# Will this change to a Trainium2 kernel pass its check?

The kernel runs 3 model parts in a row (qformer, siglip, santa) on the 8 cores of one Trainium2 chip. It is written with Tile and Bass and kept as a source tree under src/, which a build step joins into one file. The check builds it, runs it in the instruction-level simulator with the race detector on, and compares the outputs with a reference. The source before the change passes.

## The change

~~~diff
--- a/src/common/exchange.py
+++ b/src/common/exchange.py
@@ -23,9 +23,19 @@
                 self.cc.remote_dma(dst, src, remote_sem=self.slots[name], **route)
             total = len(sends) * bin(route["dma_engine_mask"]).count("1")
         self.cc.wait_inc(self.slots[name], total, acquire=list(self.posts[name]))
+    def to_half(self, name, sends):
+        slot = self.slots[name]
+        for arm in self.kit.tc.SwitchCoreId([mybir.EngineType.Pool], n=NODE):
+            rank = arm.logical % CORES
+            for other in range(rank % 2, CORES, 2):
+                for dst, src in sends(rank // 2):
+                    self.cc.remote_dma(dst, src, remote_sem=slot, **self.route(arm.logical, arm.logical - rank + other))
+            arrivals = [(len(sends(o // 2)), self.route(o, rank)["dma_engine_mask"]) for o in range(rank % 2, CORES, 2)]
+            total = sum(n * bin(mask).count("1") for n, mask in arrivals)
+            self.cc.wait_inc(slot, total, acquire=list(self.posts[name]))
     def to_first(self, name, sends):
         slot = self.slots[name]
-        masks = {rank: self.route(8 * 0 + rank, 0)["dma_engine_mask"] for rank in range(CORES)}
+        masks = {rank: self.route(rank, 0)["dma_engine_mask"] for rank in range(CORES)}
         for arm in self.kit.tc.SwitchCoreId([mybir.EngineType.Pool], n=NODE):
             rank = arm.logical % CORES
             for dst, src in sends(rank):
--- a/src/common/stream.py
+++ b/src/common/stream.py
@@ -21,6 +21,9 @@
                         s.wait("sp", (line, s.count[line]))
                     marks.append(s.mark(line, kit.sp.dma_start(dst, src), 16))
                 s.keep(marks, tensor)
+    def pause(self, gate):
+        with section(self.kit, "pause"):
+            self.kit.sp.wait_ge(self.kit.lines.gate, gate)
 def small(s, line, queue, loads):
     for _, dst, src in loads:
         mark = s.mark(line, s.engines[queue].dma_start(dst, src), 16)
--- a/src/qformer/close.py
+++ b/src/qformer/close.py
@@ -27,13 +27,13 @@
     for h in range(2):
         marks.append(copy(s, "dve", plan.mixT[h * 64 : (h + 1) * 64, 4:6, :], thirds[:, here, h, :, :].squeeze(1)))
     return marks
-def project(s, plan, banks, w, picked):
+def project(s, plan, banks, mix, w, picked=None):
     marks = []
     for i, at in enumerate(CHUNKS):
         out = s.kit.f32(banks[i])[:, : c.CHUNK]
-        pairs = [(plan.mixT[:, t, :], w[:, t, at]) for t in range(K)]
-        chain(s, out, pairs[:4], [picked[0]], start=False, stop=False)
-        marks.append(chain(s, out, pairs[4:], picked[1:], start=False))
+        pairs = [(mix[:, t, :], w[:, t, at]) for t in range(K)]
+        chain(s, out, pairs[:4], picked[:1] if picked else (), start=False, stop=False)
+        marks.append(chain(s, out, pairs[4:], picked[1:] if picked else (), start=False))
     return marks
 def norm(s, plan, banks, turn_banks, projected, out, columns, fill=None):
     kit, stats = s.kit, plan.stats.view(2, 128)
--- a/src/qformer/fold.py
+++ b/src/qformer/fold.py
@@ -1,4 +1,3 @@
-from src.common.matmul import copy, flips
 from src.common.norm import normalize, statistics
 from src.qformer import config as c
 from src.qformer.close import CHUNKS
@@ -16,13 +15,9 @@
     for i, at in enumerate(CHUNKS):
         done.append(s.op("dve", [centred[i], root], call, plan.y0[:, at], plan.rows[:, at], stats.rs, plan.b_m[:, at], alu.mult, alu.add))
     return marks[0], done
-def hand_over(s, plan, bank, eps, rows):
+def hand_over(s, plan, eps, rows):
     first, second = plan.y0[:, CHUNKS[0]], plan.y0[:, CHUNKS[1]]
     stats = plan.stats.view(3, 32)
     root, _ = statistics(s, stats, [first, second, first], eps, [[rows[0]], [rows[1]], []])
-    ready = normalize(s, "dve", stats, plan.xn0[:, :], plan.y0[:, :], [root])
-    out = s.kit.bf16(bank)[:, : c.TILES * 32]
-    moves = [(out[:, t * 32 : (t + 1) * 32], plan.xn0[:, t * 128 : (t + 1) * 128]) for t in range(c.TILES)]
-    flipped = flips(s, moves, [ready])
-    return copy(s, "dve", plan.xn0T[:, :], out, [flipped])
+    return normalize(s, "dve", stats, plan.xn0[:, :], plan.y0[:, :], [root])
 
--- a/src/qformer/layer.py
+++ b/src/qformer/layer.py
@@ -52,7 +52,7 @@
         close.residual(s, plan, rows, plan.b_o, rows=plan.x)
         picked = close.pick(s, plan, plan.all1_a, plan.all1_b)
         gate = s.gate(picked[0])
-        projected = close.project(s, plan, rows, plan.w_o, picked)
+        projected = close.project(s, plan, rows, plan.mixT, plan.w_o, picked)
         evacs = []
         def fill():
             evacs.extend(source.values(s, plan, m, bank, engine) for m, bank, engine in ((0, 4, "act"), (2, 5, "dve")))
@@ -69,6 +69,9 @@
         s.rest(plan.norm_a, *plan.stats.tensors, *kit.consts.close)
     stream.batch("w_v of siglip", gate)
     wires.swap("values", source.value_swap(plan))
+def to_half(plan):
+    third = lambda g: slice(g % 2 * 64, g % 2 * 64 + 64)
+    return lambda g: [(plan.mixT2[:, g, :], plan.mix2_a[:, :]), (plan.mixT2[third(g), 4 + g // 2, :], plan.mix2_b[:, :])]
 def cross_attention(kit, plan, wires):
     with section(kit, "cross_attention") as s:
         s.op("pool", (), kit.pool.tensor_copy, plan.norm_c[:, :, :], plan.norm_c16[:, :, :])
@@ -96,7 +99,7 @@
         s.banks([turned[2]], 4)
         s.rest(plan.x1T, plan.w_cq, plan.cq_a, plan.cq_b, plan.ck_a, plan.ck_b, plan.cv, plan.cp, plan.cpT)
         s.rest(plan.b_cq, plan.b_cv, plan.norm_c, plan.norm_c16, *plan.soft.tensors, kit.consts.eye, kit.consts.zeros, kit.consts.spill)
-    wires.post("mix2", [gather(plan.all2_a[:, :, :], plan.mix2_a[:, :], ROWS), gather(plan.all2_b[:, :, :], plan.mix2_b[:, :], ROWS)])
+    wires.to_half("mix2", to_half(plan))
 def feed_forward(kit, plan, wires, stream, pack):
     consts = kit.consts
     with section(kit, "feed_forward") as s:
@@ -106,9 +109,8 @@
         sums, banks = (4, 7), (5, 6, 0, 1, 2, 3)
         mlp.start(s, plan, sums)
         warm(s, 12, 3)
-        picked = close.pick(s, plan, plan.all2_a, plan.all2_b)
-        gate = s.gate(picked[0])
-        projected = close.project(s, plan, rows, plan.w_co, picked)
+        projected = close.project(s, plan, rows, plan.mixT2, plan.w_co)
+        gate = s.gate(projected[0])
         normed = close.norm(s, plan, rows, (2, 3), projected, plan.x2T, plan.norm_c, lambda: warm(s, 14, 5))
         hid = [mlp.up(s, plan, pack, 0, banks[0], normed), mlp.up(s, plan, pack, 1, banks[1])]
         mlp.residual(s, plan, sums)
@@ -123,7 +125,7 @@
         s.banks([out[0]], 4)
         s.banks([out[1]], 7)
         s.banks([hid[5]], 5, 6, 0, 1, 3)
-        s.rest(plan.x1T, plan.x2T, plan.all2_a, plan.all2_b, plan.mixT, plan.xn, plan.w_co, plan.w_up, plan.w_down, plan.hid)
+        s.rest(plan.x1T, plan.x2T, plan.mixT2, plan.xn, plan.w_co, plan.w_up, plan.w_down, plan.hid)
         s.rest(plan.b_co, plan.b_down, pack.cols, plan.norm_c, *plan.stats.tensors, *consts.close, *consts.quarter)
         s.rest(consts.zeros, consts.spill)
         s.banks([hid[5]], 2)
@@ -135,15 +137,16 @@
         warm(s, 10, 0)
         summed, rows = fold.rows(s, plan, (5, 6))
         gate = s.gate(summed)
-        warm(s, 16, 1)
-        done = fold.hand_over(s, plan, 0, after.EPS, rows)
+        warm(s, 20, 1)
+        done = fold.hand_over(s, plan, after.EPS, rows)
         s.keep(rows, plan.y0)
-        s.keep([done], plan.xn0T)
+        s.keep([done], plan.xn0)
         s.banks([done], 0, 1, 5, 6)
-        s.rest(plan.parts, plan.rows, plan.y0, plan.xn0, plan.g_m, plan.b_m, *plan.stats.tensors[:4])
-        s.rest(consts.fold, consts.eye, consts.power, consts.zeros)
+        s.rest(plan.parts, plan.rows, plan.y0, plan.g_m, plan.b_m, *plan.stats.tensors[:4])
+        s.rest(consts.fold, consts.power, consts.zeros)
     stream.batch("w_down b of siglip", gate)
-    wires.post("xn0", [gather(plan.all_xn0T[:, :, :], plan.xn0T[:, :], ROWS)])
+    wires.post("xn0", [gather(plan.all_xn0[:, :, :], plan.xn0[:, :], "R (t r) n -> S (R r) t n", t=2)])
+def rows_out(kit, plan, wires):
     wires.post("y0", [gather(plan.all_y0[:, :, :], plan.y0[:, :], "R (t r) n -> S (R r) t n", t=2)])
 def output(kit, plan):
     rows = kit.outs[0][:, :].rearrange("(t p) n -> p t n", t=2)
--- a/src/qformer/plan.py
+++ b/src/qformer/plan.py
@@ -56,7 +56,7 @@
                 "cq_b": bf(64, c.HALF),
             },
         ).values()
-        self.rows, self.xn0 = lay("act", {"rows0": ([32, c.DIM], F32), "xn0": bf(32, c.DIM)}, at=12288).values()
+        (self.rows,) = lay("act", {"rows0": ([32, c.DIM], F32)}, at=12288).values()
         self.wire(kit)
         self.vectors(kit)
     def wire(self, kit):
@@ -70,12 +70,11 @@
                 "all1_b": bf(64, 8, c.HALF),
                 "mix2_a": bf(128, c.HALF),
                 "mix2_b": bf(64, c.HALF),
-                "all2_a": bf(128, 8, c.HALF),
-                "all2_b": bf(64, 8, c.HALF),
+                "mixT2": bf(128, c.TILES, c.HALF),
                 "part": bf(128, c.DIM),
                 "parts": bf(128, c.DIM),
-                "xn0T": bf(128, c.TILES * 32),
-                "all_xn0T": bf(128, 8, c.TILES * 32),
+                "xn0": bf(32, c.DIM),
+                "all_xn0": bf(128, 2, c.DIM),
                 "y0": bf(32, c.DIM),
                 "all_y0": bf(128, 2, c.DIM),
             },
@@ -87,10 +86,9 @@
             "keys": [self.ck_a[:, 1, :], self.ck_b[:, 1, :]],
             "values": [self.cv[:, 4:8, :]],
             "mix1": [self.all1_a[:, :, :], self.all1_b[:, :, :]],
-            "mix2": [self.all2_a[:, :, :], self.all2_b[:, :, :]],
+            "mix2": [self.mixT2[:, :, :]],
             "parts": [self.parts[:, :]],
-            "xn0": [self.all_xn0T[:, :, :]],
-            "y0": [self.all_y0[:, :, :]],
+            "xn0": [self.all_xn0[:, :, :]],
         }
     def vectors(self, kit):
         row = lambda n: ([1, n], BF16)
--- a/src/santa/attention.py
+++ b/src/santa/attention.py
@@ -15,17 +15,20 @@
         marks.append(copy(s, engine, plan.kT[:, 3 * n : 3 * n + 3, : c.PAST], bank, [done]))
     return marks
 def spread(s, plan):
-    kit = s.kit
-    arrived = plan.q_in[:, :, :].rearrange("p R (h m i) -> p i m R h", h=2, i=2)
+    kit, thin = s.kit, c.THIN
+    part = lambda at: plan.received[:, :, c.COLS + at : c.COLS + at + thin]
+    row = copy(s, "act", plan.k_row[:, :].rearrange("p (R n) -> p R n", R=8), part(0))
+    values = part(thin).unsqueeze(1).to_broadcast([c.BLOCK, c.BLOCK, 8, thin])
+    v_out = copy(s, "pool", plan.v[NEW, :, 2, :].rearrange("p b (R n) -> p b R n", R=8), values)
+    heads = kit.bf16(3)[:, : c.HEADS * c.BLOCK]
+    cuts = [(heads[:, g * c.BLOCK : (g + 1) * c.BLOCK], plan.received[:, g // 2, g % 2 * 128 : g % 2 * 128 + 128]) for g in range(16)]
+    flipped = flips(s, cuts)
+    turned = kit.bf16(4)[:, : c.BLOCK]
+    key = flips(s, [(turned, plan.k_row[:, :])], [row])
+    by_pair = heads.rearrange("p (g m i) -> p i m g", g=c.HEADS, i=2)
     for i in range(2):
-        out = plan.q[:, i::2, 16 * i : 16 * i + 16].rearrange("p m (R h) -> p m R h", h=2)
-        q_out = copy(s, "dve", out, arrived[:, i, :, :, :])
-    row = copy(s, "dve", plan.k_row[:, :].rearrange("p (R n) -> p R n", R=8), plan.kv_in[:, :, : c.THIN])
-    turned = kit.bf16(4)[:, : c.BLOCK]
-    flipped = flips(s, [(turned, plan.k_row[:, :])], [row])
-    k_out = copy(s, "dve", plan.kT[:, :, c.PAST :], turned.unsqueeze(1).to_broadcast([128, c.BLOCK, c.BLOCK]), [flipped])
-    values = plan.kv_in[:, :, c.THIN :].unsqueeze(1).to_broadcast([c.BLOCK, c.BLOCK, 8, c.THIN])
-    v_out = copy(s, "pool", plan.v[NEW, :, 2, :].rearrange("p b (R n) -> p b R n", R=8), values)
+        q_out = copy(s, "dve", plan.q[:, i::2, 16 * i : 16 * i + 16], by_pair[:, i, :, :], [flipped], scale=c.SCALE)
+    k_out = copy(s, "dve", plan.kT[:, :, c.PAST :], turned.unsqueeze(1).to_broadcast([128, c.BLOCK, c.BLOCK]), [key])
     return q_out, k_out, v_out
 def scores(s, plan, spread_marks):
     kit, marks = s.kit, []
--- a/src/santa/layer.py
+++ b/src/santa/layer.py
@@ -10,31 +10,30 @@
         warm(s, 6, 4)
         project.start(s, plan)
         arrived = project.arrive(s, plan, received)
-        q_out, kv_out = project.project(s, plan, arrived)
-        s.keep([q_out], plan.q_out)
-        s.keep([kv_out], plan.kv_out)
+        sent = project.project(s, plan, arrived)
+        s.keep([sent], plan.sent)
         s.keep([blank], plan.q)
         s.banks(keys, 0, 1)
-        s.banks([q_out], 2, 4)
-        s.banks([kv_out], 3)
-        s.rest(received, plan.hT, plan.w_q, plan.w_kv, plan.b_kv, plan.k, plan.kT, plan.pack.cols)
+        s.banks([sent], 2, 4, 5, 6)
+        s.rest(received, plan.hT, plan.w, plan.b, plan.k, plan.kT, plan.pack.cols)
         s.rest(kit.consts.eye, kit.consts.ones, kit.consts.zeros)
-    wires.post("q", [scatter(plan.q_in[:, :, :], plan.q_out[:, :, :], "R p S n -> S p R n")])
-    wires.post("kv", [scatter(plan.kv_in[:, :, :], plan.kv_out[:, :], "R (S b) n -> S b R n")])
+    wires.post("qkv", [scatter(plan.received[:, :, :], plan.sent[:, :], "R (S b) n -> S b R n")])
 def attend(kit, plan, wires):
     with section(kit, "santa_attention") as s:
         warm(s, 10, 7)
         *ready, values = attention.spread(s, plan)
+        gate = s.gate(values)
         scored = attention.scores(s, plan, ready)
         warm(s, 8, 0)
         exps, last, mixed = attention.attend(s, plan, scored, values)
         s.keep([mixed], plan.mix)
-        s.banks([mixed], 0, 4)
+        s.banks([mixed], 0, 3, 4)
         s.banks([exps[1]], 5, 6)
         s.banks([last], 7)
-        s.rest(plan.q_in, plan.kv_in, plan.q, plan.k_row, plan.kT, plan.v, plan.p, plan.pT, plan.own, plan.far)
+        s.rest(plan.received, plan.q, plan.k_row, plan.kT, plan.v, plan.p, plan.pT, plan.own, plan.far)
         s.rest(*plan.soft.tensors, kit.consts.eye, kit.consts.zeros)
     wires.post("mix", [gather(plan.all_mix[:, :, :], plan.mix[:, :], ROWS)])
+    return gate
 def finish(kit, plan, wires, x):
     with section(kit, "santa_close") as s:
         close.residual(s, plan, x)
--- a/src/santa/loads.py
+++ b/src/santa/loads.py
@@ -7,16 +7,18 @@
         tile = lambda j, n: past[:, 0, j * 128 : j * 128 + n, :].rearrange("b s e -> s b e")
         parts = [(dst[:, :, j, :], tile(j, 128)) for j in range(2)]
         yield f"{name} of santa", dst, [*parts, (dst[0:64, :, 2, :], tile(2, 64))]
-    yield by_rows("w_q of santa", plan.w_q, ins["santa_w_q"])
-    rows = lambda name: ins["santa_" + name].rearrange("(k p) n -> p k n", p=128)
-    parts = [(plan.w_kv[:, :, i * c.THIN : (i + 1) * c.THIN], rows(name)) for i, name in enumerate(("w_k", "w_v"))]
-    yield "w_kv of santa", plan.w_kv, parts
+    parts, at = [], 0
+    for name in ("w_q", "w_k", "w_v"):
+        src = ins["santa_" + name].rearrange("(k p) n -> p k n", p=128)
+        parts.append((plan.w[:, :, at : at + src.shape[2]], src))
+        at += src.shape[2]
+    yield "w_qkv of santa", plan.w, parts
     yield by_rows("w_o of santa", plan.w_o, ins["santa_w_o"])
 def late_vectors(kit, plan):
     ins, pack = kit.ins, plan.pack
-    for name in ("g_a", "b_a", "b_q"):
+    for name in ("g_a", "b_a"):
         yield from pack.load_flat(name + " of santa", ins["santa_" + name])
     yield row(plan.b_o, ins["santa_b_o"])
-    for i, name in enumerate(("b_k", "b_v")):
-        yield row(plan.b_kv, ins["santa_" + name], at=i * c.THIN)
+    for name, at in (("b_q", 0), ("b_k", c.COLS), ("b_v", c.COLS + c.THIN)):
+        yield row(plan.b, ins["santa_" + name], at=at)
 
--- a/src/santa/plan.py
+++ b/src/santa/plan.py
@@ -6,7 +6,7 @@
         bf = lambda *shape: (list(shape), BF16)
         lay = kit.line_up
         for name, tensor in {
-            **lay("a4", {"t_w_q": bf(128, c.TILES, c.COLS), "t_w_kv": bf(128, c.TILES, 2 * c.THIN)}),
+            **lay("a4", {"t_w": bf(128, c.TILES, c.COLS + 2 * c.THIN)}),
             **lay("a3", {"t_k": bf(128, c.BLOCK, 3, 128), "t_v": bf(128, c.BLOCK, 3, 128)}),
             **lay("act", {"t_kT": bf(128, c.BLOCK, c.KEYS), "t_w_o": bf(128, c.TILES, c.COLS)}),
             **lay("kv", {"t_hT": bf(128, c.TILES, c.ROWS), "t_q": bf(128, c.BLOCK, 32), "k_row": bf(c.BLOCK, 128)}),
@@ -14,10 +14,8 @@
             **lay(
                 "wire",
                 {
-                    "t_q_out": bf(128, 8, 24),
-                    "t_q_in": bf(128, 8, 24),
-                    "t_kv_out": bf(c.ROWS, 2 * c.THIN),
-                    "t_kv_in": bf(c.BLOCK, 8, 2 * c.THIN),
+                    "t_sent": bf(c.ROWS, c.COLS + 2 * c.THIN),
+                    "received": bf(c.BLOCK, 8, c.COLS + 2 * c.THIN),
                     "t_mix": bf(128, c.HEADS * c.BLOCK),
                     "t_all_mix": bf(128, 8, c.HEADS * c.BLOCK),
                     "t_y2": bf(c.ROWS, c.COLS),
@@ -28,14 +26,14 @@
         }.items():
             setattr(self, name.removeprefix("t_"), tensor)
         self.pack = pack
-        rows = {"b_kv": bf(1, 2 * c.THIN), "t_b_o": bf(1, c.COLS)}
+        rows = {"t_b": bf(1, c.COLS + 2 * c.THIN), "t_b_o": bf(1, c.COLS)}
         rows |= {"own": bf(2, 32), "far": bf(2, 6, c.BLOCK), "own32": ([2, 32], F32), "far32": ([2, 6, c.BLOCK], F32)}
-        self.b_kv, self.b_o, self.own, self.far, self.own32, self.far32 = lay("vec", rows, vec_at).values()
-        self.soft = Soft(kit, "sa", "vec", vec_at + 1344, 128, 2)
-    def posts(self):
+        self.b, self.b_o, self.own, self.far, self.own32, self.far32 = lay("vec", rows, vec_at).values()
+        self.soft = Soft(kit, "sa", "vec", vec_at + 1856, 128, 2)
+    def posts(self, before):
         return {
-            "q": [self.q_in[:, :, :]],
-            "kv": [self.kv_in[:, :, :]],
+            "y1": [before.all_y1[:, :, :, :]],
+            "qkv": [self.received[:, :, :]],
             "mix": [self.all_mix[:, :, :]],
             "y2": [self.all_y2[:, :, :]],
         }
--- a/src/santa/project.py
+++ b/src/santa/project.py
@@ -1,27 +1,25 @@
-from src.common.matmul import add_col, affine_col, chain, copy
+from src.common.matmul import affine_col, chain, copy, flips
 from src.santa import config as c
+BANKS = (4, 5, 6)
+ORDER = (0, 3, 1, 2, 4, 9, 10, 5, 11, 6, 12, 7, 8, 13, 15, 14)
+def start(s, plan):
+    out, n = s.kit.f32(2)[: c.ROWS, : c.COLS + 2 * c.THIN], c.ROWS
+    s.op("pe", (), s.kit.pe.matmul, out, s.kit.consts.ones[:, :n], plan.b[:, :], start=True, stop=False)
 def arrive(s, plan, received):
-    grouped = received[:, 0:6, :].rearrange("p R (k r) -> p k R r", k=c.ONCE_TILES)
-    marks = []
-    for t in range(c.TILES):
-        engine = ("dve", "act", "dve", "pool")[t % 4]
-        out = plan.hT[:, t, :].rearrange("p (R r) -> p R r", r=16)
+    kit, marks = s.kit, {}
+    spot = lambda t: kit.bf16(BANKS[t // 3])[:, t % 3 * 128 : t % 3 * 128 + c.ROWS]
+    rows = slice(0, c.ROWS)
+    flipped = [
+        flips(s, [(spot(t), received[rows, t * 128 : (t + 1) * 128]) for t in range(3 * n, 3 * n + 3)]) for n in range(3)
+    ]
+    for t in ORDER:
+        once = t % c.ONCE_TILES
         cols = plan.pack.col("g_a of santa", t), plan.pack.col("b_a of santa", t)
-        marks.append(affine_col(s, engine, out, grouped[:, t % c.ONCE_TILES, :, :], *cols))
+        engine = ("dve", "act", "dve")[once // 3]
+        marks[t] = affine_col(s, engine, plan.hT[:, t, :], spot(once), *cols, [flipped[once // 3]])
     return marks
-def start(s, plan):
-    out = s.kit.f32(3)[: c.ROWS, : 2 * c.THIN]
-    s.op("pe", (), s.kit.pe.matmul, out, s.kit.consts.ones[:, : c.ROWS], plan.b_kv[:, :], start=True, stop=False)
 def project(s, plan, arrived):
-    kit = s.kit
-    q, kv = kit.f32(2), kit.f32(3)[: c.ROWS, : 2 * c.THIN]
-    for h in range(c.OWN):
-        cols, at = slice(h * c.HEAD, (h + 1) * c.HEAD), slice(h * c.ROWS, (h + 1) * c.ROWS)
-        q_done = chain(s, q[:, at], [(plan.w_q[:, t, cols], plan.hT[:, t, :]) for t in range(c.TILES)], each=arrived)
-    kv_done = chain(s, kv, [(plan.hT[:, t, :], plan.w_kv[:, t, :]) for t in range(c.TILES)], start=False)
-    for h in range(c.OWN):
-        at = q[:, h * c.ROWS : (h + 1) * c.ROWS].rearrange("p (s b) -> p s b", b=c.BLOCK)
-        out = plan.q_out[:, :, h * c.BLOCK : (h + 1) * c.BLOCK]
-        q_out = add_col(s, "dve", out, at, plan.pack.col("b_q of santa", h), [q_done], scale=c.SCALE)
-    return q_out, copy(s, "act", plan.kv_out[:, :], kv, [kv_done])
+    out = s.kit.f32(2)[: c.ROWS, : c.COLS + 2 * c.THIN]
+    done = chain(s, out, [(plan.hT[:, t, :], plan.w[:, t, :]) for t in ORDER], start=False, each=[arrived[t] for t in ORDER])
+    return copy(s, "dve", plan.sent[:, :], out, [done])
 
--- a/src/schedule.py
+++ b/src/schedule.py
@@ -32,7 +32,7 @@
         stream = Stream(kit, loads)
         wires = Exchange(kit, one.posts())
         start(kit, one, two, three)
-        stream.batch("w_cq")
+        stream.batch("w_o")
         qformer.self_attention(kit, one, wires)
         qformer.source_keys(kit, one, wires)
         qformer.first_close(kit, one, wires, stream)
@@ -40,16 +40,19 @@
         qformer.feed_forward(kit, one, wires, stream, two.pack)
         qformer.hand_over(kit, one, wires, stream)
         wires.close()
+        wires = Exchange(kit, two.posts(one))
+        qformer.rows_out(kit, one, wires)
+        siglip.attend(kit, two, wires, stream, one.all_xn0)
         qformer.output(kit, one)
-        wires = Exchange(kit, two.posts())
-        siglip.attend(kit, two, wires, stream, one.all_xn0T)
         siglip.feed_forward(kit, two, wires, stream, one.all_y0)
         siglip.hand_over(kit, two, wires, three)
         wires.close()
+        wires = Exchange(kit, three.posts(two))
+        siglip.rows_out(kit, two, wires)
+        santa.columns(kit, three, wires, two.all_xn3)
+        gate = santa.attend(kit, three, wires)
+        stream.pause(gate)
         siglip.output(kit, two)
-        wires = Exchange(kit, three.posts())
-        santa.columns(kit, three, wires, two.all_xn3T)
-        santa.attend(kit, three, wires)
         santa.finish(kit, three, wires, two.x2_cols)
         wires.close()
         santa.output(kit, three)
--- a/src/siglip/attention.py
+++ b/src/siglip/attention.py
@@ -4,13 +4,16 @@
 DIMS = slice(0, c.HEAD)
 UNITS = [(h, i) for h in range(c.HEADS) for i in range(2)]
 def arrive(s, plan, received):
-    grouped = received[:, :, :].rearrange("p R (k t r) -> p k t R r", k=c.ONCE_TILES, t=2)
-    marks = []
+    kit, flipped, marks = s.kit, [], []
+    banks = (0, 5, 6, 7, 3, 4)
+    for t, bank in enumerate(banks):
+        spots = kit.bf16(bank)[:, 0:256]
+        cut = slice(t * 128, (t + 1) * 128)
+        flipped.append(flips(s, [(spots[:, i * 128 : (i + 1) * 128], received[:, i, cut]) for i in range(2)]))
     for t in range(c.TILES):
-        engine = ("dve", "act")[t % 2]
-        out = plan.hT[:, t, :].rearrange("p (t R r) -> p t R r", t=2, r=16)
+        once, engine = t % c.ONCE_TILES, ("dve", "act")[t % 2]
         cols = plan.pack.col("g_a", t), plan.pack.col("b_a", t)
-        marks.append(affine_col(s, engine, out, grouped[:, t % c.ONCE_TILES, :, :, :], *cols))
+        marks.append(affine_col(s, engine, plan.hT[:, t, :], kit.bf16(banks[once])[:, 0:256], *cols, [flipped[once]]))
     return marks
 def project(s, plan, arrived):
     kit, pack = s.kit, plan.pack
@@ -22,7 +25,7 @@
     q_out = [add_col(s, "dve", plan.q[:, h, :], q[:, h * 256 : (h + 1) * 256], pack.col("b_q", h, DIMS), [q_done], c.SCALE) for h in range(2)]
     k_out = []
     for h, engine in enumerate(("act", "dve")):
-        done = chain(s, k[h], pairs(plan.w_k, h))
+        done = chain(s, k[h], pairs(plan.w_k, h), arrived[-2:])
         k_out.append(add_col(s, engine, plan.k[:, h, :], k[h], pack.col("b_k", h, DIMS), [done]))
     rows = lambda i: [(plan.hT[:, t, i * 128 : (i + 1) * 128], plan.w_v[:, t, :]) for t in range(c.TILES)]
     chain(s, v[:, 0 : c.COLS], rows(0))
--- a/src/siglip/config.py
+++ b/src/siglip/config.py
@@ -21,7 +21,6 @@
     "b_v thin": 1,
     "b_up": 6,
     **dict.fromkeys(("g_a of santa", "b_a of santa"), 16),
-    "b_q of santa": 2,
 }
 def hidden(m):
     return min(128, HIDDEN - m * 128)
--- a/src/siglip/fold.py
+++ b/src/siglip/fold.py
@@ -1,4 +1,4 @@
-from src.common.matmul import copy, flips
+from src.common.matmul import copy
 from src.common.norm import finish_statistics, normalize
 from src.siglip import config as c
 from src.siglip.close import CHUNKS
@@ -13,7 +13,7 @@
 def widen(s, plan, rows):
     copy(s, "pool", plan.y1_wide[:, : c.DIM], plan.y1[0:16, :], rows)
     return copy(s, "pool", plan.y1_wide[:, c.DIM :], plan.y1[0:16, :TWICE])
-def hand_over(s, plan, bank, eps, rows):
+def hand_over(s, plan, eps, rows):
     kit, stats = s.kit, plan.stats.view(5, 16)
     st, cuts = stats.st, (0, 448, TWICE, c.DIM)
     for i in range(3):
@@ -21,9 +21,5 @@
         seen = s.op("dve", rows, kit.dve.bn_stats, entry, chunk)
     again = s.op("dve", [seen], kit.dve.tensor_copy, st[:, 0:12], st[:, 12:24])
     root = finish_statistics(s, stats, eps, again)
-    ready = normalize(s, "dve", stats, plan.xnt[:, :], plan.y1[0:16, :], [root])
-    out = kit.bf16(bank)[:, : c.TILES * 16]
-    moves = [(out[:, t * 16 : (t + 1) * 16], plan.xnt[:, t * 128 : (t + 1) * 128]) for t in range(c.TILES)]
-    flipped = flips(s, moves, [ready])
-    return copy(s, "dve", plan.xn3T[:, :], out, [flipped])
+    return normalize(s, "dve", stats, plan.xn3[:, :], plan.y1[0:16, :], [root])
 
--- a/src/siglip/layer.py
+++ b/src/siglip/layer.py
@@ -59,18 +59,19 @@
         keys = keys_ahead.past_keys(s, next_plan, (0, 1), (6, 7), "act")
         rows = fold.rows(s, plan, (3, 4, 2))
         warm(s, 16, 0)
-        done = fold.hand_over(s, plan, 5, after.EPS, rows)
+        done = fold.hand_over(s, plan, after.EPS, rows)
         wide = fold.widen(s, plan, rows)
-        s.keep([done], plan.xn3T)
+        s.keep([done], plan.xn3)
         s.keep(rows, plan.y1)
         s.keep([wide], plan.y1_wide)
         s.banks(rows, 3, 4, 2)
-        s.banks([done], 5, 0)
+        s.banks([done], 0)
         s.banks(keys, 6, 7)
-        s.rest(plan.parts, plan.y1, plan.xnt, next_plan.k, next_plan.kT, *plan.stats.tensors[:4])
+        s.rest(plan.parts, plan.y1, next_plan.k, next_plan.kT, *plan.stats.tensors[:4])
         s.rest(kit.consts.fold, kit.consts.eye, kit.consts.power, kit.consts.zeros)
-    wires.post("xn3", [gather(plan.all_xn3T[:, :, :], plan.xn3T[:, :], "R p n -> S p R n")])
+    wires.post("xn3", [gather(plan.all_xn3[:, :], plan.xn3[:, :], "R r n -> S (R r) n")])
     wires.post("cols3", [scatter(plan.x2_cols[:, :], plan.y1_wide[:, :], "R r (S n) -> S (R r) n")])
+def rows_out(kit, plan, wires):
     wires.post("y1", [gather(plan.all_y1[:, :, :, :], plan.y1[:, :], "R (t r) n -> S t R r n", t=2)])
 def output(kit, plan):
     kit.sp.dma_start(kit.outs[1][:, :], plan.all_y1[:, :, :, :].rearrange("t R r n -> (t R r) n"))
--- a/src/siglip/plan.py
+++ b/src/siglip/plan.py
@@ -24,10 +24,10 @@
                 },
             ),
             **lay("kv", {"s_xn": bf(128, c.DIM), "hmT": bf(128, c.TILES, c.HALF), "s_hid": bf(128, c.HIDDEN_TILES, c.HALF)}),
-            **lay("row", {"x": bf(128, c.ONCE), "x1": bf(128, c.DIM), "s_xnt": bf(16, c.DIM)}),
+            **lay("row", {"x": bf(128, c.ONCE), "x1": bf(128, c.DIM)}),
             **lay("wire", {"s_mix_a": bf(128, 8, c.HALF), "s_mix_b": bf(64, 8, c.HALF), "s_all_a": bf(128, 8, c.HALF),
                            "s_all_b": bf(128, c.HALF), "s_part": bf(128, c.DIM), "s_parts": bf(128, c.DIM)}, at=20352),
-            **lay("wire", {"xn3T": bf(128, c.TILES * 16), "all_xn3T": bf(128, 8, c.TILES * 16), "x2_cols": bf(128, 256),
+            **lay("wire", {"xn3": bf(16, c.DIM), "all_xn3": bf(128, c.DIM), "x2_cols": bf(128, 256),
                            "y1_wide": bf(16, 2048), "y1": bf(32, c.DIM)}),
         }.items():
             setattr(self, name.removeprefix("s_"), tensor)
@@ -39,12 +39,12 @@
         self.soft = Soft(kit, "ss", "vec", at, 128, 4)
         self.stats = Stats(kit, "sn", "vec", at + Soft.size(4), 128, 6)
         self.end = at + Soft.size(4) + Stats.size(6)
-    def posts(self):
+    def posts(self, before):
         return {
+            "y0": [before.all_y0[:, :, :]],
             "mix3": [self.all_a[:, :, :], self.all_b[:, :]],
             "parts3": [self.parts[:, :]],
-            "xn3": [self.all_xn3T[:, :, :]],
+            "xn3": [self.all_xn3[:, :]],
             "cols3": [self.x2_cols[:, :]],
-            "y1": [self.all_y1[:, :, :, :]],
         }
 
~~~

## Review

The diff swaps stream.batch("w_cq") for stream.batch("w_o") in src/schedule.py, adds Stream.pause, moves the gate of feed_forward and adds one in santa attend. Which lines across src name batch, gate, pause or the loads w_o and w_cq, and so set the order in which weights are streamed?

~~~text
$ grep -rnE 'batch\(|gate|pause|w_cq|"w_o|by_rows|first\(' src
src/schedule.py:35:        stream.batch("w_cq")
src/common/stream.py:5:    def batch(self, until, gate=None):
src/common/stream.py:8:            if gate is not None:
src/common/stream.py:9:                kit.sp.wait_ge(kit.lines.gate, gate)
src/common/stream.py:28:def by_rows(name, tensor, src):
src/common/order.py:9:        self.gate, self.opened = tc.alloc_semaphore("gate"), 0
src/common/order.py:30:    def gate(self, *marks):
src/common/order.py:33:        self.kit.pool.nop().then_inc(lines.gate, 1)
src/common/exchange.py:26:    def to_first(self, name, sends):
src/common/softmax.py:15:    return s.op("dve", after, s.kit.dve.tensor_reduce, soft.nb[rows, cols], scores, X, ALU.max, negate=True)
src/qformer/cross.py:9:        done = chain(s, at, [(plan.w_cq[:, t, cols], plan.x1T[:, t, :]) for t in range(c.TILES)])
src/qformer/cross.py:30:        top = s.op("dve", [scored[2 * h + i]], kit.dve.tensor_reduce, nb[:, at + i : at + i + 1], halves[i], kit.X, kit.ALU.max, negate=True)
src/qformer/layer.py:54:        gate = s.gate(picked[0])
src/qformer/layer.py:70:    stream.batch("w_v of siglip", gate)
src/qformer/layer.py:97:        s.rest(plan.x1T, plan.w_cq, plan.cq_a, plan.cq_b, plan.ck_a, plan.ck_b, plan.cv, plan.cp, plan.cpT)
src/qformer/layer.py:110:        gate = s.gate(picked[0])
src/qformer/layer.py:130:    stream.batch("w_down a of siglip", gate)
src/qformer/layer.py:137:        gate = s.gate(summed)
src/qformer/layer.py:145:    stream.batch("w_down b of siglip", gate)
src/qformer/plan.py:38:                "w_o": bf(128, c.TILES, c.DIM),
src/qformer/plan.py:46:        self.w_cq, self.mixT, self.xn, self.x1T, self.x2T, self.hid, self.cq_a, self.cq_b = lay(
src/qformer/plan.py:49:                "w_cq": bf(128, c.TILES, c.COLS),
src/qformer/loads.py:1:from src.common.stream import by_blocks, by_rows, row
src/qformer/loads.py:16:    yield "w_o", plan.w_o, mix_rows(plan.w_o, ins["qformer_w_o"])
src/qformer/loads.py:18:    yield load(by_blocks, "w_cq")
src/qformer/loads.py:21:    yield load(by_rows, "w_down")
src/santa/layer.py:46:    wires.to_first("y2", lambda rank: [(plan.all_y2[:, rank, :], plan.y2[:, :])])
src/santa/loads.py:1:from src.common.stream import by_rows, row
src/santa/loads.py:10:    yield by_rows("w_q of santa", plan.w_q, ins["santa_w_q"])
src/santa/loads.py:14:    yield by_rows("w_o of santa", plan.w_o, ins["santa_w_o"])
src/siglip/layer.py:12:        gate = s.gate(arrived[0])
src/siglip/layer.py:25:    stream.batch("w_o of siglip", gate)
src/siglip/layer.py:37:        gate = s.gate(projected[0])
src/siglip/layer.py:55:    stream.batch("w_o of santa", gate)
src/siglip/loads.py:1:from src.common.stream import by_rows, row
src/siglip/loads.py:6:        yield by_rows(f"{name} of siglip", getattr(plan, name), ins["siglip_" + name])
src/siglip/loads.py:7:    yield by_rows("w_up of siglip", plan.w_up, ins["siglip_w_up"])
src/siglip/loads.py:12:    yield "w_o of siglip", plan.w_o, mix_rows(plan.w_o, ins["siglip_w_o"])
~~~

The grep showed that src/schedule.py:35 streams the first batch up to w_cq, that src/qformer/loads.py:16 yields w_o before w_cq at line 18, and that src/qformer/layer.py:70 starts the next batch behind a gate. What do batch and its mark and keep calls in src/common/stream.py do with the gate, the queue and the waits?

~~~text
$ cat -n src/common/stream.py | sed -n '1,60p'
1	from src.common.order import RING, section
2	class Stream:
3	    def __init__(self, kit, loads):
4	        self.kit, self.todo, self.turn = kit, list(loads), 0
5	    def batch(self, until, gate=None):
6	        kit = self.kit
7	        with section(kit, "stream") as s:
8	            if gate is not None:
9	                kit.sp.wait_ge(kit.lines.gate, gate)
10	            name = None
11	            while name != until:
12	                name, tensor, parts = self.todo.pop(0)
13	                if name.startswith("vec"):
14	                    small(s, name, "sp", parts)
15	                    continue
16	                marks = []
17	                for dst, src in parts:
18	                    line = f"load{self.turn % RING}"
19	                    self.turn += 1
20	                    if s.count.get(line):
21	                        s.wait("sp", (line, s.count[line]))
22	                    marks.append(s.mark(line, kit.sp.dma_start(dst, src), 16))
23	                s.keep(marks, tensor)
24	def small(s, line, queue, loads):
25	    for _, dst, src in loads:
26	        mark = s.mark(line, s.engines[queue].dma_start(dst, src), 16)
27	    s.keep([mark], *{id(tensor): tensor for tensor, _, _ in loads}.values())
28	def by_rows(name, tensor, src):
29	    return name, tensor, [(tensor[:, :, :], src.rearrange("(k p) n -> p k n", p=128))]
30	def by_blocks(name, tensor, src):
31	    return name, tensor, [(tensor[:, :, :], src.rearrange("(p k) n -> p k n", p=128))]
32	def row(tensor, src, at=0):
33	    rows, n = tensor.shape[0], src.shape[0]
34	    src = src.unsqueeze(0)
35	    return tensor, tensor[:, at : at + n], src if rows == 1 else src.to_broadcast([rows, n])
~~~

The grep showed src/qformer/loads.py:16-21 holding w_o, w_cq and w_down in this order. Which loads lie between w_o and w_cq, and which would move behind the gate of src/qformer/layer.py:70 when the first batch ends at w_o?

~~~text
$ cat -n src/qformer/loads.py | sed -n '1,60p'
1	from src.common.stream import by_blocks, by_rows, row
2	from src.qformer import config as c
3	def early_vectors(kit, plan):
4	    ins = kit.ins
5	    rows = lambda *names: [row(getattr(plan, name), ins["qformer_" + name]) for name in names]
6	    cols = [part for name in ("b_v", "b_ck") for part in head_columns(getattr(plan, name), ins["qformer_" + name])]
7	    return rows("b_q", "b_k"), [*cols, *rows("b_o"), *columns(ins, plan.norm_a16, "a")]
8	def source(kit, plan):
9	    ins = kit.ins
10	    load = lambda order, name: order(name, getattr(plan, name), ins["qformer_" + name])
11	    mem = ins["qformer_mem"]
12	    yield "x", plan.xs, [(plan.xs[:, :, :], ins["qformer_x"].rearrange("(i p) n -> p i n", p=128))]
13	    yield from (load(by_blocks, name) for name in ("w_k", "w_q", "w_v"))
14	    yield "mem", plan.mem, [(plan.mem[:, i, :], mem[i * 128 : (i + 1) * 128, :]) for i in range(4)]
15	    yield load(by_blocks, "w_ck")
16	    yield "w_o", plan.w_o, mix_rows(plan.w_o, ins["qformer_w_o"])
17	    yield load(by_blocks, "w_cv")
18	    yield load(by_blocks, "w_cq")
19	    yield "w_co", plan.w_co, mix_rows(plan.w_co, ins["qformer_w_co"])
20	    yield load(by_blocks, "w_up")
21	    yield load(by_rows, "w_down")
22	def middle_vectors(kit, plan):
23	    for name in ("b_cq", "b_cv"):
24	        yield from head_columns(getattr(plan, name), kit.ins["qformer_" + name])
25	def late_vectors(kit, plan, pack):
26	    ins = kit.ins
27	    yield from pack.load_flat("b_up", ins["qformer_b_up"])
28	    for name in ("b_co", "b_down", "g_m", "b_m"):
29	        yield row(getattr(plan, name), ins["qformer_" + name])
30	    yield from columns(ins, plan.norm_c16, "c")
31	def head_columns(tensor, src):
32	    return [(tensor, tensor[:, 0:1], src[0:128].unsqueeze(1)), (tensor, tensor[0:64, 1:2], src[128:192].unsqueeze(1))]
33	def columns(ins, tensor, name):
34	    for i, kind in enumerate("gb"):
35	        yield tensor, tensor[:, i, :], ins[f"qformer_{kind}_{name}"].rearrange("(p k) -> p k", p=128)
36	def mix_rows(dst, src):
37	    grouped = src.rearrange("(g j) n -> j g n", j=c.COLS)
38	    pairs = src.rearrange("(j h r) n -> h r j n", h=2, r=c.COLS)
39	    return [
40	        (dst[:, 0:4, :], grouped[0:128, :, :]),
41	        (dst[0:64, 4:6, :], pairs[0, 128:192, :, :]),
42	        (dst[64:128, 4:6, :], pairs[1, 128:192, :, :]),
43	    ]
~~~

src/qformer/loads.py:16-18 showed w_cv and w_cq behind w_o, so stream.batch("w_o") in src/schedule.py leaves both for the gated batch. Which lines read or place w_cv and define source.values, called from the fill in src/qformer/layer.py first_close, before that batch?

~~~text
$ grep -rnE 'w_cv|def values|def past_values|source\.|hand_over|def line_up|def keep|def rest|def chain|\.todo|early_vectors|source\(' src
src/schedule.py:10:from src.qformer.loads import early_vectors, middle_vectors
src/schedule.py:31:        loads = [*qformer_source(kit, one), ("vec2", None, vectors), *siglip_source(kit, two), *santa_source(kit, three)]
src/schedule.py:41:        qformer.hand_over(kit, one, wires, stream)
src/schedule.py:47:        siglip.hand_over(kit, two, wires, three)
src/schedule.py:59:        first, rest = early_vectors(kit, one)
src/common/arena.py:36:    def line_up(self, zone, items, at=0):
src/common/stream.py:4:        self.kit, self.todo, self.turn = kit, list(loads), 0
src/common/stream.py:12:                name, tensor, parts = self.todo.pop(0)
src/common/order.py:36:    def keep(self, marks, *tensors):
src/common/order.py:39:    def rest(self, *tensors):
src/common/matmul.py:4:def chain(s, out, pairs, after=(), start=True, stop=True, each=None):
src/qformer/layer.py:14:        evacs = [source.turn(s, plan, 0, 2, "act")]
src/qformer/layer.py:18:                evacs.append(source.turn_rest(s, plan, 0, 3, "dve"))
src/qformer/layer.py:20:                evacs.append(source.turn(s, plan, 1, 7, "dve"))
src/qformer/layer.py:24:            source.turn(s, plan, 2, 4, "act"),
src/qformer/layer.py:25:            source.turn(s, plan, 3, 0, "dve"),
src/qformer/layer.py:26:            source.turn_rest(s, plan, 2, 5, "act"),
src/qformer/layer.py:41:        a, b = source.keys(s, plan, (2, 7))
src/qformer/layer.py:48:    wires.swap("keys", source.key_swap(plan))
src/qformer/layer.py:58:            evacs.extend(source.values(s, plan, m, bank, engine) for m, bank, engine in ((0, 4, "act"), (2, 5, "dve")))
src/qformer/layer.py:68:        s.rest(plan.x, plan.all1_a, plan.all1_b, plan.mixT, plan.xn, plan.w_o, plan.w_cv, plan.memT, plan.b_o)
src/qformer/layer.py:71:    wires.swap("values", source.value_swap(plan))
src/qformer/layer.py:132:def hand_over(kit, plan, wires, stream):
src/qformer/layer.py:139:        done = fold.hand_over(s, plan, 0, after.EPS, rows)
src/qformer/source.py:24:def values(s, plan, m, bank, engine):
src/qformer/source.py:28:        done = chain(s, out[:, i * 192 : (i + 1) * 192], [(plan.memT[:, t, at], plan.w_cv[:, t, :]) for t in range(K)])
src/qformer/plan.py:33:        self.w_ck, self.w_cv, self.w_o, self.w_co = lay(
src/qformer/plan.py:37:                "w_cv": bf(128, c.SOURCE_TILES, c.COLS),
src/qformer/fold.py:19:def hand_over(s, plan, bank, eps, rows):
src/qformer/loads.py:3:def early_vectors(kit, plan):
src/qformer/loads.py:8:def source(kit, plan):
src/qformer/loads.py:17:    yield load(by_blocks, "w_cv")
src/santa/loads.py:3:def source(kit, plan):
src/siglip/layer.py:57:def hand_over(kit, plan, wires, next_plan):
src/siglip/layer.py:62:        done = fold.hand_over(s, plan, 5, after.EPS, rows)
src/siglip/fold.py:16:def hand_over(s, plan, bank, eps, rows):
src/siglip/loads.py:3:def source(kit, plan):
~~~

src/common/stream.py:8-27 showed that a batch given a gate waits on it on the SP queue, that a batch without one does not, and that loads are registered through s.keep. What do keep, rest, wait, gate and op in src/common/order.py do when an operation reads a tensor whose load has not been registered yet?

~~~text
$ cat -n src/common/order.py | sed -n '1,80p'
1	from contextlib import contextmanager
2	ENGINES = ("pe", "act", "dve", "pool")
3	RING = 4
4	VECTORS = 3
5	class Lines:
6	    def __init__(self, tc):
7	        names = [*ENGINES, *(f"load{k}" for k in range(RING)), *(f"vec{k}" for k in range(VECTORS))]
8	        self.semaphores = {name: tc.alloc_semaphore(name) for name in names}
9	        self.gate, self.opened = tc.alloc_semaphore("gate"), 0
10	def whole(tensor):
11	    return tensor[tuple(slice(None) for _ in tensor.shape)]
12	class Section:
13	    def __init__(self, kit, lines, done):
14	        self.kit, self.lines, self.done = kit, lines, done
15	        self.count, self.reached = {}, {}
16	        self.engines = {"pe": kit.pe, "act": kit.act, "dve": kit.dve, "pool": kit.pool, "sp": kit.sp}
17	    def mark(self, line, ins, by=1):
18	        ins.then_inc(self.lines[line], by)
19	        self.count[line] = self.count.get(line, 0) + by
20	        return line, self.count[line]
21	    def wait(self, engine, *marks):
22	        for mark in marks:
23	            line, n = mark
24	            if self.reached.get((engine, line), 0) < n:
25	                self.engines[engine].wait_ge(self.lines[line], n)
26	                self.reached[engine, line] = n
27	    def op(self, engine, after, call, *args, **kwargs):
28	        self.wait(engine, *after)
29	        return self.mark(engine, call(*args, **kwargs))
30	    def gate(self, *marks):
31	        self.wait("pool", *marks)
32	        lines = self.kit.lines
33	        self.kit.pool.nop().then_inc(lines.gate, 1)
34	        lines.opened += 1
35	        return lines.opened
36	    def keep(self, marks, *tensors):
37	        for line, n in marks:
38	            self.done.setdefault((self.lines[line], n), []).extend(whole(t) for t in tensors)
39	    def rest(self, *tensors):
40	        self.keep([*self.count.items()], *tensors)
41	    def banks(self, marks, *numbers):
42	        self.keep(marks, *(self.kit.arena.banks[k] for k in numbers))
43	@contextmanager
44	def section(kit, name):
45	    done = {}
46	    with kit.tc.tile_critical(name=name, done=done):
47	        s = Section(kit, kit.lines.semaphores, done)
48	        yield s
49	        s.rest()
~~~

src/common/order.py:36-49 showed that keep and rest register done marks for tile_critical; it shows no check for a missing load. source.values at src/qformer/source.py:28 reads w_cv. Does src/qformer/layer.py call the fill inside first_close, ahead of the gated batch at line 70?

~~~text
$ cat -n src/qformer/layer.py | sed -n '44,100p'
44	        s.keep([b], plan.ck_b)
45	        s.banks([a], 2)
46	        s.banks([b], 7)
47	        s.rest(plan.memT, plan.w_ck, plan.b_ck, plan.norm_a, plan.norm_a16)
48	    wires.swap("keys", source.key_swap(plan))
49	def first_close(kit, plan, wires, stream):
50	    with section(kit, "first_close") as s:
51	        rows = (0, 1)
52	        close.residual(s, plan, rows, plan.b_o, rows=plan.x)
53	        picked = close.pick(s, plan, plan.all1_a, plan.all1_b)
54	        gate = s.gate(picked[0])
55	        projected = close.project(s, plan, rows, plan.w_o, picked)
56	        evacs = []
57	        def fill():
58	            evacs.extend(source.values(s, plan, m, bank, engine) for m, bank, engine in ((0, 4, "act"), (2, 5, "dve")))
59	        normed = close.norm(s, plan, rows, (6, 3), projected, plan.x1T, plan.norm_a, fill)
60	        out = [evac() for evac in evacs]
61	        s.keep(out, plan.cv)
62	        s.banks(out[:1], 4)
63	        s.banks(out[1:], 5)
64	        s.keep([normed[2], normed[5]], plan.x1T)
65	        s.banks([normed[2]], 6)
66	        s.banks([normed[5]], 3)
67	        s.banks([normed[2], normed[5]], 0, 1)
68	        s.rest(plan.x, plan.all1_a, plan.all1_b, plan.mixT, plan.xn, plan.w_o, plan.w_cv, plan.memT, plan.b_o)
69	        s.rest(plan.norm_a, *plan.stats.tensors, *kit.consts.close)
70	    stream.batch("w_v of siglip", gate)
71	    wires.swap("values", source.value_swap(plan))
72	def cross_attention(kit, plan, wires):
73	    with section(kit, "cross_attention") as s:
74	        s.op("pool", (), kit.pool.tensor_copy, plan.norm_c[:, :, :], plan.norm_c16[:, :, :])
75	        asked = cross.queries(s, plan, 2, ())
76	        banks = (4, 5, 6, 7, 0, 1)
77	        scored = cross.scores(s, plan, banks, [asked[1]])
78	        warm(s, 10, 3)
79	        exps, turned = [], []
80	        for h in range(3):
81	            exps.append(cross.soften(s, plan, h, banks, scored))
82	            if h == 2:
83	                preload(s, kit.ACT.Gelu_apprx_tanh)
84	            if h:
85	                shared = cross.spread(s, plan, h - 1, exps[h - 1])
86	                turned.append(cross.turn(s, plan, h - 1, (2, 3)[h - 1], shared)("dve"))
87	        shared = cross.spread(s, plan, 2, exps[2])
88	        turned.append(cross.turn(s, plan, 2, 4, shared)("act"))
89	        mixed = cross.mix(s, plan, (5, 6), turned)
90	        s.keep([mixed[0]], plan.mix2_a)
91	        s.keep([mixed[1]], plan.mix2_b)
92	        s.banks([mixed[0]], 5)
93	        s.banks([mixed[1]], 6)
94	        s.banks([exps[2][1]], 0, 1, 7)
95	        s.banks([turned[1]], 2, 3)
96	        s.banks([turned[2]], 4)
97	        s.rest(plan.x1T, plan.w_cq, plan.cq_a, plan.cq_b, plan.ck_a, plan.ck_b, plan.cv, plan.cp, plan.cpT)
98	        s.rest(plan.b_cq, plan.b_cv, plan.norm_c, plan.norm_c16, *plan.soft.tensors, kit.consts.eye, kit.consts.zeros, kit.consts.spill)
99	    wires.post("mix2", [gather(plan.all2_a[:, :, :], plan.mix2_a[:, :], ROWS), gather(plan.all2_b[:, :, :], plan.mix2_b[:, :], ROWS)])
100	def feed_forward(kit, plan, wires, stream, pack):
~~~

The grep showed src/qformer/source.py:24 defining values, whose line 28 takes w_cv as an operand of chain, and src/qformer/layer.py:68 resting w_cv in first_close. What does values wait for before it multiplies by w_cv, and which operand or mark could stand for the load?

~~~text
$ cat -n src/qformer/source.py | sed -n '1,45p'
1	from src.common.matmul import add_col, chain, copy, flips
2	from src.qformer import config as c
3	K = c.SOURCE_TILES
4	LOW = slice(0, 64)
5	def turn(s, plan, m, bank, engine, after=()):
6	    spots = s.kit.bf16(bank).rearrange("p (k n) -> p k n", k=8)
7	    flipped = flips(s, [(spots[:, k, :], plan.mem[:, m, k::K]) for k in range(8)], after)
8	    return lambda: copy(s, engine, plan.memT[:, 0:8, m * 128 : (m + 1) * 128], spots, [flipped])
9	def turn_rest(s, plan, m, bank, engine, after=()):
10	    spots = s.kit.bf16(bank)[:, : 6 * 128].rearrange("p (k n) -> p k n", k=3)
11	    moves = [(spots[:, k, i * 128 : (i + 1) * 128], plan.mem[:, m + i, 8 + k :: K]) for i in range(2) for k in range(3)]
12	    flipped = flips(s, moves, after)
13	    return lambda: copy(s, engine, plan.memT[:, 8:11, m * 128 : (m + 2) * 128], spots, [flipped])
14	def keys(s, plan, banks):
15	    kit, marks = s.kit, []
16	    for bank, rows, cols, dst, bias, engine in (
17	        (banks[0], slice(0, 128), slice(0, 128), plan.ck_a, plan.b_ck[:, 0:1], "dve"),
18	        (banks[1], LOW, slice(128, 192), plan.ck_b, plan.b_ck[LOW, 1:2], "act"),
19	    ):
20	        out = kit.f32(bank)[rows, :]
21	        done = chain(s, out, [(plan.w_ck[:, t, cols], plan.memT[:, t, :]) for t in range(K)])
22	        marks.append(add_col(s, engine, dst[:, 0, :], out, bias, [done]))
23	    return marks
24	def values(s, plan, m, bank, engine):
25	    out = s.kit.f32(bank)
26	    for i in range(2):
27	        at = slice((m + i) * 128, (m + i + 1) * 128)
28	        done = chain(s, out[:, i * 192 : (i + 1) * 192], [(plan.memT[:, t, at], plan.w_cv[:, t, :]) for t in range(K)])
29	    rows = plan.cv[:, m : m + 2, :].rearrange("p i n -> p (i n)")
30	    return lambda: copy(s, engine, rows, out[:, 0:384], [done])
31	def key_swap(plan):
32	    return [(plan.ck_a[:, 1, :], plan.ck_a[:, 0, :]), (plan.ck_b[:, 1, :], plan.ck_b[:, 0, :])]
33	def value_swap(plan):
34	    return [(plan.cv[:, 4:8, :], plan.cv[:, 0:4, :])]
~~~

The grep showed src/qformer/plan.py:33-38 placing w_ck, w_cv, w_o and w_co with lay. In which zone does w_cv lie, and which other tensors of src/qformer/plan.py stand in that zone?

~~~text
$ cat -n src/qformer/plan.py | sed -n '1,62p'
1	from src.common.arena import BF16, F32
2	from src.common.norm import Stats
3	from src.common.softmax import Soft
4	from src.qformer import config as c
5	class Plan:
6	    def __init__(self, kit):
7	        bf = lambda *shape: (list(shape), BF16)
8	        lay = kit.line_up
9	        for name, tensor in lay(
10	            "act",
11	            {
12	                "xs": bf(128, 2, c.DIM),
13	                "x": bf(128, c.DIM),
14	                "xqT": bf(128, c.TILES, c.HALF),
15	                "w_q": bf(128, c.TILES, c.COLS),
16	                "w_k": bf(128, c.TILES, c.COLS),
17	                "w_v": bf(128, c.TILES, c.COLS),
18	                "xsT": bf(128, c.TILES, c.POSITIONS),
19	                "q_a": bf(128, c.HALF),
20	                "q_b": bf(64, c.HALF),
21	                "k_a": bf(128, c.POSITIONS),
22	                "k_b": bf(64, c.POSITIONS),
23	                "v": bf(128, 2, c.COLS),
24	                "p": bf(128, c.HEADS, c.POSITIONS),
25	                "pT": bf(128, c.HEADS * 2, c.HALF),
26	            },
27	        ).items():
28	            setattr(self, name, tensor)
29	        wide = {"cp": bf(128, c.HEADS, c.SOURCE), "cpT": bf(128, c.HEADS * 8, c.HALF)}
30	        self.cp, self.cpT = lay("act", wide, at=3 * c.DIM * 2).values()
31	        self.mem = kit.place("mem", "a0", 0, [128, 4, c.SOURCE_DIM])
32	        self.memT = kit.place("memT", "a1", 0, [128, c.SOURCE_TILES, c.OWN])
33	        self.w_ck, self.w_cv, self.w_o, self.w_co = lay(
34	            "a2",
35	            {
36	                "w_ck": bf(128, c.SOURCE_TILES, c.COLS),
37	                "w_cv": bf(128, c.SOURCE_TILES, c.COLS),
38	                "w_o": bf(128, c.TILES, c.DIM),
39	                "w_co": bf(128, c.TILES, c.DIM),
40	            },
41	        ).values()
42	        self.w_up, self.w_down = lay("a3", {"w_up": bf(128, c.TILES, c.HIDDEN), "w_down": bf(128, c.TILES, c.DIM)}).values()
43	        self.ck_a, self.ck_b, self.cv = lay(
44	            "kv", {"ck_a": bf(128, 2, c.OWN), "ck_b": bf(64, 2, c.OWN), "cv": bf(128, 8, c.COLS)}
45	        ).values()
46	        self.w_cq, self.mixT, self.xn, self.x1T, self.x2T, self.hid, self.cq_a, self.cq_b = lay(
47	            "row",
48	            {
49	                "w_cq": bf(128, c.TILES, c.COLS),
50	                "mixT": bf(128, c.TILES, c.HALF),
51	                "xn": bf(128, c.DIM),
52	                "x1T": bf(128, c.TILES, c.HALF),
53	                "x2T": bf(128, c.TILES, c.HALF),
54	                "hid": bf(128, c.TILES, c.HALF),
55	                "cq_a": bf(128, c.HALF),
56	                "cq_b": bf(64, c.HALF),
57	            },
58	        ).values()
59	        self.rows, self.xn0 = lay("act", {"rows0": ([32, c.DIM], F32), "xn0": bf(32, c.DIM)}, at=12288).values()
60	        self.wire(kit)
61	        self.vectors(kit)
62	    def wire(self, kit):
~~~

src/qformer/plan.py:33-41 placed w_cv in zone a2 between w_ck and w_o, and src/qformer/layer.py:57-70 showed fill multiplying by it before the gated batch; src/qformer/source.py:28 passes chain no mark. Which lines in the libraries deal with a read of a tensor that nothing has written yet: refusal, NaN or a reported bad read?

~~~text
$ grep -rnE 'uninit|unwritten|never written|not written|before (it|any|the first) .*writ|read.before.writ|no writer|poison' lib/concourse
(library or docs, not printed)
~~~

The previous lines did not show where a2 lies in memory. Which lines of src set the zones a0 to a4, bind memory with place, and name other tenants of a2, so that bytes of an earlier tensor could stand under w_cv at the first run of first_close?

~~~text
$ grep -rnE '\"a2\"|\"a1\"|zone|def place|memset|tile_critical|def norm|fill\(' src
src/schedule.py:58:        read = s.op("dve", (), kit.dve.memset, three.own32[:, ds(kit.half["dve"], 1)], 0.0)
src/schedule.py:64:        blank = s.op("pool", (), kit.pool.memset, three.all_y2[:, :, :], 0.0)
src/common/norm.py:6:    def __init__(self, kit, name, zone, at, rows, chunks):
src/common/norm.py:9:        self.tensors = list(kit.line_up(zone, {f"{name}_{k}": f32(n) for k, n in sizes}, at).values())
src/common/norm.py:32:def normalize(s, engine, stats, out, in_, after):
src/common/arena.py:8:    "a1": 22528,
src/common/arena.py:9:    "a2": 26880,
src/common/arena.py:29:    def place(self, name, zone, at, shape, dtype=BF16):
src/common/arena.py:30:        start, size = self.at[zone]
src/common/arena.py:34:        assert at % 32 == 0 and at + need <= size, (name, zone, at, need, size)
src/common/arena.py:36:    def line_up(self, zone, items, at=0):
src/common/arena.py:39:            placed[name] = self.place(name, zone, at, shape, dtype)
src/common/order.py:46:    with kit.tc.tile_critical(name=name, done=done):
src/common/consts.py:28:        zeros = s.op("dve", (), dve.memset, self.zeros[:, :], 0.0)
src/common/consts.py:29:        zero = s.op("pool", (), pool.memset, eye32, 0.0)
src/common/consts.py:34:        s.op("pool", (), pool.memset, self.power[:, :], -0.5)
src/common/consts.py:35:        s.op("pool", (), pool.memset, self.ones[:, :], 1.0)
src/common/consts.py:36:        rows = s.op("pool", (), pool.memset, self.ones4[:, :], 0.25)
src/common/vectors.py:25:        s.keep([s.op("pool", (), self.kit.pool.memset, self.rows[:, :], 0.0)], self.rows)
src/common/softmax.py:7:    def __init__(self, kit, name, zone, at, rows, n):
src/common/softmax.py:8:        placed = kit.line_up(zone, {f"{name}_{k}": ([rows, n], F32) for k in ("nb", "sm", "rc")}, at)
src/qformer/selfattn.py:72:        fill(h)
src/qformer/layer.py:16:        def fill(h):
src/qformer/layer.py:57:        def fill():
src/qformer/close.py:38:def norm(s, plan, banks, turn_banks, projected, out, columns, fill=None):
src/qformer/close.py:48:        fill()
src/qformer/plan.py:32:        self.memT = kit.place("memT", "a1", 0, [128, c.SOURCE_TILES, c.OWN])
src/qformer/plan.py:34:            "a2",
src/santa/layer.py:8:        blank = s.op("pool", (), kit.pool.memset, plan.q[:, :, :], 0.0)
src/santa/plan.py:47:        blank = s.op("pool", (), pool.memset, tensor, start)
src/build.py:181:    def place(name):
src/siglip/close.py:21:def norm(s, plan, banks, turn_banks, projected, fill):
src/siglip/close.py:31:    fill()
src/siglip/plan.py:12:            **lay("a2", {"s_w_o": bf(128, c.TILES, c.DIM)}),
src/siglip/plan.py:13:            **lay("a1", {"s_w_up": bf(128, c.TILES, c.HIDDEN)}),
src/siglip/attention.py:40:    pad = s.op("pool", (), kit.pool.memset, plan.v[:, :, c.COLS :], 0.0)
~~~

The grep of src showed a2 used by src/qformer/plan.py:34 and src/siglip/plan.py:12; the library grep showed poisoned 0xFF memory and check_uninitialized_reads at lib/concourse/timeline_sim.py:176. Does Tile itself refuse a read of a tensor with no earlier writer, or does the read reach the simulator?

~~~text
$ grep -rnE '(read|reads|reading|used|consumed)[^.]{0,40}(with no|without|has no|no prior|no earlier|before)[^.]{0,25}(writ|produc)|[Uu]ninitiali[sz]ed (read|mem|SBUF|tile|data)|read of unwritten|never been written' lib/concourse
(library or docs, not printed)
~~~

The grep matched no Tile line that refuses such a read, which is weak evidence because the wording may differ. lib/concourse/tile_autobufs.py:3927, from the earlier grep, speaks of genuinely unwritten tiles. What does Tile do at these lines with a tile that is read without having been written?

~~~text
$ cat -n lib/concourse/tile_autobufs.py | sed -n '3895,3960p'
(library or docs, not printed)
~~~

src/qformer/layer.py:57-70 and src/qformer/source.py:28 put the read of w_cv before its load. The remaining wire, semaphore, PSUM and santa hazards were not opened. Which outcome does the check give on the changed kernel?

## Verdict

1. The change ends the first batch of src/schedule.py at w_o instead of w_cq. In src/qformer/loads.py:16-18 the order is w_o, w_cv, w_cq, so w_cv and w_cq move to the next batch, "w_v of siglip".
2. Before, src/common/stream.py:11-23 emitted the w_cv load ahead of self_attention, and s.keep registered its mark for w_cv.
3. Now src/qformer/layer.py:70 emits that load after the first_close section. The fill at lines 57-59 lies inside that section, and src/qformer/source.py:28 multiplies memT by w_cv there. chain gets no mark for the load, and the load is emitted only after the first_close section, so no earlier write of w_cv orders the read.
4. src/qformer/plan.py:33-38 places w_cv in zone a2; the a2 tenant printed from outside qformer is w_o of siglip, whose load comes later. The bytes are likely still the 0xFF poison of the simulator, so the read is likely reported as unwritten memory.
5. w_cq is read in cross_attention, after the gated batch, so its load still precedes the read. The gate opens on the pool engine after picked[0] (line 54) and does not need w_cv, so a deadlock from it is unlikely.
6. Open and weighed lower: a refusal by Tile outside the lines read, semaphore counts of to_half, the renamed wire tiles, PSUM banks in siglip and santa, and the pause gate.

Forecast: bad read.

## The check

~~~text
tile_stack_qformer_siglip_santa.py: 38 modules, 1720 lines
E   concourse.bass_interp.WorkerFailure: Worker process crashed during simulation: 1 (exit code 1), 2 (exit code 1), 3 (exit code 1), 4 (exit code 1), 5 (exit code 1), 6 (exit code 1), 7 (exit code 1), 8 (exit code 1)
E   Worker 1 raised RuntimeError: Attempt to read data for sbuf tensor timed_kernel/w_cv_125 (id: 36) accessed memory that's uninitialized [len(self.mem_ids) = 153]
E   caused by RuntimeError: in instruction I-880: OpDebugInfo(OpDebugInfoData { op_name: None, tensorizer_id: None, filename: Some("tile_stack_qformer_siglip_santa.py"), lineno: Some(674), bass_funcname: Some("common_matmul__chain"), kernel_name: Some("test_tile_stack_qformer_siglip_santa:timed_kernel"), 
E   (The other workers' errors are in this exception's `raised`, and on stderr.)
1 failed
~~~

## Finding the cause

The check showed the uninitialized read of w_cv in common_matmul__chain, as the order of src/qformer/loads.py:16-18 and src/qformer/layer.py:57-70 implied. This patch ends the first batch at w_cv, so w_cq stays behind the gate. Does the kernel pass once w_cv is loaded ahead of first_close?

The message names w_cv, read uninitialized by a matmul of chain. src/qformer/source.py:28 reads w_cv in values, and src/qformer/layer.py:57-59 runs values as the fill inside first_close. The changed call stream.batch("w_o") in src/schedule.py stops at src/qformer/loads.py:16, one entry ahead of w_cv at line 17. The load of w_cv is then emitted by stream.batch("w_v of siglip", gate) at src/qformer/layer.py:70, after the section that reads it, so the matmul comes first in program order and nothing makes it wait for a load. Ending the batch at "w_cv" restores the load before the read and still keeps w_cq at line 18 behind the gate.

~~~diff
--- a/src/schedule.py
+++ b/src/schedule.py
@@ -32,7 +32,7 @@
         stream = Stream(kit, loads)
         wires = Exchange(kit, one.posts())
         start(kit, one, two, three)
-        stream.batch("w_o")
+        stream.batch("w_cv")
         qformer.self_attention(kit, one, wires)
         qformer.source_keys(kit, one, wires)
         qformer.first_close(kit, one, wires, stream)
~~~

The uninitialized read of w_cv should disappear, because its load is emitted before first_close. The load of w_cq stays behind the gate and ahead of cross_attention. The check likely passes, although the wire and santa parts of the change were not traced.

~~~text
tile_stack_qformer_siglip_santa.py: 38 modules, 1720 lines
Relative error of output 0 in the simulator: 4.840e-03
Relative error of output 1 in the simulator: 5.903e-03
Relative error of output 2 in the simulator: 6.651e-03
1 passed
~~~

## Why

The change ended the first batch in src/schedule.py at w_o. Since src/qformer/loads.py:16-18 yields w_o, then w_cv, then w_cq, the load of w_cv moved to the batch at src/qformer/layer.py:70. That batch is emitted after the first_close section, whose fill (lines 57-58) calls source.values, and src/qformer/source.py:28 multiplies memT by w_cv. The changed kernel failed with an uninitialized read of w_cv_125 in common_matmul__chain. Ending the batch at w_cv, with nothing else altered, made the check pass, so the runs isolate the batch boundary as the cause. In these runs the kernel failed when the load of w_cv was emitted after first_close, which reads it, and passed when that load was emitted in the first batch, ahead of the section.

Read before the verdict: src/common/stream.py:1-60, src/qformer/loads.py:1-60, src/common/order.py:1-80, src/qformer/layer.py:44-100, src/qformer/source.py:1-45, src/qformer/plan.py:1-62, lib/concourse/tile_autobufs.py:3895-3960.
